# Will this change to a Trainium2 kernel pass its check?

The kernel runs 3 model parts in a row (gpt2xl, stablelm, starcoder3) on the 8 cores of one Trainium2 chip. It is written with Tile and Bass and kept as a source tree under src/, which a build step joins into one file. The check builds it, runs it in the instruction-level simulator with the race detector on, and compares the outputs with a reference. The source before the change passes.

## The change

~~~diff
--- a/src/common/norm.py
+++ b/src/common/norm.py
@@ -19,6 +19,7 @@
     g, lo, n = m.nc.gpsimd, mv.start_partition(), mv.shape[0]
     m.dve.wait(mark)
     m.pool.wait(m.dve.tick(m.nc.vector.tensor_scalar(mv[:, 1:2], mv[:, 1:2], eps, None, ALU.add)))
+    m.pool.settle()
     root = m.pool.tick(g.tensor_tensor(mv[:, 2:3], mv[:, 1:2], m.minus_half[lo:lo + n, :], ALU.pow))
     s.last(m.dve, mv)
     if bias:
--- a/src/gpt2xl/front.py
+++ b/src/gpt2xl/front.py
@@ -23,8 +23,8 @@
         w24, owned, b24 = loads.head24(m, s)
         x.append(owned)
         tables = head24.load_tables(m, s)
+        loads.bias_out(m, s)
         vectors.rest(m, s)
-        loads.mlp(m, s)
         g_a = None
         scaled, centred, turned, xhat_free, leave, used, cols = {}, {}, {}, {}, {}, 0, None
         for step in ORDER:
@@ -34,11 +34,13 @@
                 if b == 5:
                     pads.attention(m, s)
                     pads.head24(m, s)
+                    pads.later(m, s)
             elif step[0] == "C":
                 g_a = g_a or consts.turned(m, s, m.stage1, m.cols1, 0, 26, m.bank[4])
                 centred[b] = norm1.centre(m, s, b, scaled[b], xhat_free.get(b - 3))
                 if b == 5:
                     loads.out(m, s, centred[5])
+                    loads.mlp(m, s)
             elif step == "T6":
                 turned[b] = head24.turn(m, s, centred[b], m.xhat[0][0:96, :], m.bank[0:2], g_a)
             elif step[0] == "T":
--- a/src/schedule.py
+++ b/src/schedule.py
@@ -34,9 +34,8 @@
     attention.run_a(m, state)
     exchanges.scatter_mix(m, x, 0)
     with section(m, "own") as s:
+        project.residual(m, s)
         constants3.signed_sine(m, s)
-        pads.later(m, s)
-        project.residual(m, s)
     attention.run_b(m, state)
     exchanges.scatter_mix(m, x, 1)
     with section(m, "b_down") as s:
@@ -46,6 +45,7 @@
 def gpt2xl_middle(m, x):
     with section(m, "project") as s:
         mixT = project.turned(m, s, m.bank[0:2])
+        keys3.load(m, s, m.Kn, "k_past", m.pe.mark())
         pads.repeated(m, s)
         mark = project.multiply(m, s, mixT, m.bank[2:6])
         norm2.run(m, s, mark, m.bank[6:8] + m.bank[0:2])
@@ -157,8 +157,6 @@
     prologue(m)
     front.run(m)
     with section(m, "vectors") as s:
-        loads.bias_out(m, s)
-        keys3.load(m, s, m.Kn, "k_past")
         consts.turned(m, s, m.stage1c, m.cols1, 30, 33, m.bank[6])
         consts.turned(m, s, m.stage2, m.cols2, 0, 80, m.bank[7])
     phase(m, 5, [m.mixown, m.K24, m.V24], gpt2xl_attention)
~~~

## Review

The diff adds m.pool.settle() in src/common/norm.py between a vector add and a GpSimd power, and moves loads in src/gpt2xl/front.py. This look starts at the norm hunk: what do the lines around it wait for, and who reads mv?

~~~text
$ cat -n src/common/norm.py | sed -n '1,60p'
1	from concourse import mybir
2	ALU = mybir.AluOpType
3	ACT = mybir.ActivationFunctionType
4	def stats(m, s, src, chunks, st, mv, ready, again=0):
5	    nc, n = m.nc, len(chunks)
6	    m.dve.wait(*ready)
7	    for i, (a, size) in enumerate(chunks):
8	        mark = m.dve.tick(nc.vector.bn_stats(st[:, i, :], src[:, a:a + size]))
9	    return aggregate(m, s, st, mv, n, mark, again)
10	def aggregate(m, s, st, mv, n, mark, again=0):
11	    nc = m.nc
12	    m.dve.wait(mark)
13	    if again:
14	        m.dve.wait(m.dve.tick(nc.vector.tensor_copy(st[:, n:n + again, :], st[:, 0:again, :])))
15	    mark = m.dve.tick(nc.vector.bn_aggr(mv[:, 0:2], st[:, 0:n + again, :]))
16	    s.last(m.dve, st, mv)
17	    return mark
18	def scales(m, s, mv, eps, mark, bias=True):
19	    g, lo, n = m.nc.gpsimd, mv.start_partition(), mv.shape[0]
20	    m.dve.wait(mark)
21	    m.pool.wait(m.dve.tick(m.nc.vector.tensor_scalar(mv[:, 1:2], mv[:, 1:2], eps, None, ALU.add)))
22	    root = m.pool.tick(g.tensor_tensor(mv[:, 2:3], mv[:, 1:2], m.minus_half[lo:lo + n, :], ALU.pow))
23	    s.last(m.dve, mv)
24	    if bias:
25	        m.pool.wait(root)
26	        mark = m.pool.tick(g.tensor_scalar(mv[:, 3:4], mv[:, 0:1], mv[:, 2:3], -1.0, ALU.mult, ALU.mult))
27	    s.last(m.pool, mv, m.minus_half)
28	    return root, mark
29	def centred(m, s, line, out, src, mv, *ready):
30	    line.wait(*ready)
31	    if line is m.act:
32	        inst = m.nc.scalar.activation(out, src, ACT.Identity, bias=mv[:, 3:4], scale=mv[:, 2:3])
33	    else:
34	        inst = m.nc.vector.tensor_scalar(out, src, mv[:, 0:1], mv[:, 2:3], ALU.subtract, ALU.mult)
35	    mark = line.tick(inst)
36	    s.last(line, out, src, mv)
37	    return mark
~~~

Line 21 makes GpSimd wait for the vector add and line 22 raises mv to a power with m.minus_half; the lines do not show what settle does or who fills minus_half. Following settle from the diff and minus_half from line 22: where are both defined and used?

~~~text
$ grep -rnE 'settle|minus_half|pads\.later|def later|bias_out|loads\.mlp|keys3\.load|pads\.repeated|def mlp' src
src/schedule.py:38:        pads.later(m, s)
src/schedule.py:49:        pads.repeated(m, s)
src/schedule.py:59:        keys3.load(m, s, m.V3, "v_past")
src/schedule.py:114:        m.act.tick(m.nc.scalar.activation(m.warm, m.minus_half, mybir.ActivationFunctionType.Exp))
src/schedule.py:115:        s.last(m.act, m.warm, m.minus_half)
src/schedule.py:160:        loads.bias_out(m, s)
src/schedule.py:161:        keys3.load(m, s, m.Kn, "k_past")
src/common/norm.py:22:    root = m.pool.tick(g.tensor_tensor(mv[:, 2:3], mv[:, 1:2], m.minus_half[lo:lo + n, :], ALU.pow))
src/common/norm.py:27:    s.last(m.pool, mv, m.minus_half)
src/common/lines.py:18:    def settle(self):
src/common/tables.py:11:    m.minus_half = p("minus_half", "K", 1792, [128, 1], F32)
src/common/consts.py:14:    g.memset(m.minus_half, -0.5)
src/common/consts.py:16:    m.nc.scalar.activation(m.warm, m.minus_half, mybir.ActivationFunctionType.Exp)
src/gpt2xl/norm2.py:21:    m.pool.settle()
src/gpt2xl/project.py:6:    m.pool.settle()
src/gpt2xl/front.py:27:        loads.mlp(m, s)
src/gpt2xl/head24.py:47:        m.pool.settle()
src/gpt2xl/head24.py:49:        m.pool.settle()
src/gpt2xl/pads.py:7:    m.pool.settle()
src/gpt2xl/pads.py:10:    m.pool.settle()
src/gpt2xl/pads.py:13:    m.pool.settle()
src/gpt2xl/pads.py:18:    m.pool.settle()
src/gpt2xl/pads.py:21:    m.pool.settle()
src/gpt2xl/pads.py:23:    m.pool.settle()
src/gpt2xl/pads.py:26:def later(m, s):
src/gpt2xl/pads.py:27:    m.pool.settle()
src/gpt2xl/pads.py:32:    m.pool.settle()
src/gpt2xl/loads.py:26:def mlp(m, s):
src/gpt2xl/loads.py:31:def bias_out(m, s):
src/stablelm/down.py:22:    m.pool.settle()
~~~

settle is defined at src/common/lines.py:18, and minus_half is filled at src/common/consts.py:14. The diff moves pads.later into the front, and the grep puts it at src/gpt2xl/pads.py:26. Which tiles does later write, and what does it wait for before writing?

~~~text
$ cat -n src/gpt2xl/pads.py | sed -n '1,50p'
1	from src.gpt2xl import config as c
2	def first(m):
3	    for t in (*m.wqk, m.wv, m.w24, *m.hT, m.hTown):
4	        m.nc.gpsimd.memset(t[64:128, 12, :], 0.0)
5	def attention(m, s):
6	    g = m.nc.gpsimd
7	    m.pool.settle()
8	    for t in (*m.QT, *m.KTr):
9	        m.pool.tick(g.memset(t[64:128, :, :], 0.0))
10	    m.pool.settle()
11	    for t in m.KTr:
12	        m.pool.tick(g.memset(t[64:65, :, :], 1.0))
13	    m.pool.settle()
14	    m.pool.tick(g.memset(m.V[:, :, :, 64:65], 1.0))
15	    s.last(m.pool, m.V, *m.QT, *m.KTr)
16	def head24(m, s):
17	    g = m.nc.gpsimd
18	    m.pool.settle()
19	    for t in (m.K24, m.qT24):
20	        m.pool.tick(g.memset(t[64:128], 0.0))
21	    m.pool.settle()
22	    m.pool.tick(g.memset(m.K24[64:65, :, :], 1.0))
23	    m.pool.settle()
24	    m.pool.tick(g.memset(m.V24[:, :, 64:65], 1.0))
25	    s.last(m.pool, m.K24, m.qT24, m.V24)
26	def later(m, s):
27	    m.pool.settle()
28	    for t in (m.wo, m.wup):
29	        m.pool.tick(m.nc.gpsimd.memset(t[64:128, 12, :], 0.0))
30	    s.last(m.pool, m.wo, m.wup)
31	def repeated(m, s):
32	    m.pool.settle()
33	    src = m.wup[:, :, 768:800].unsqueeze(2).to_broadcast([128, c.KT, 4, 32])
34	    m.pool.tick(m.nc.gpsimd.tensor_copy(m.wup6.rearrange("p k (g n) -> p k g n", g=4), src))
35	    s.last(m.pool, m.wup, m.wup6)
~~~

The grep put settle at src/common/lines.py:18; the question of what it does is open. This look follows it: which counts does settle wait for, and how do wait, tick and mark keep GpSimd order?

~~~text
$ cat -n src/common/lines.py | sed -n '1,80p'
1	from contextlib import contextmanager
2	class Line:
3	    def __init__(self, m, name, engine, step=1):
4	        self.name, self.e, self.sem, self.step = name, engine, m.tc.alloc_semaphore("line_" + name), step
5	        self.n, self.seen, self.part = 0, {}, None
6	    def tick(self, inst):
7	        inst.then_inc(self.sem, self.step)
8	        self.n += self.step
9	        return self, self.n, self.part
10	    def wait(self, *marks):
11	        for mark in marks:
12	            if mark is None or mark[2] != self.part or self.seen.get(mark[0].name, 0) >= mark[1]:
13	                continue
14	            self.seen[mark[0].name] = mark[1]
15	            self.e.wait_ge(mark[0].sem, mark[1])
16	    def mark(self):
17	        return self, self.n, self.part
18	    def settle(self):
19	        self.wait(self.mark())
20	class Section:
21	    def __init__(self, m, serial):
22	        self.m, self.ends, self.serial = m, {}, serial
23	    def last(self, line, *tensors):
24	        for t in tensors:
25	            name = t.tensor.name
26	            self.ends.setdefault(name, [self.m.arena.whole[name], {}])[1][line.name] = (line, line.n)
27	    def fill(self, done):
28	        for t, by in self.ends.values():
29	            for line, n in by.values():
30	                done.setdefault((line.sem, n), []).append(t)
31	        for line in self.m.lines:
32	            if line.n:
33	                done.setdefault((line.sem, line.n), [])
34	@contextmanager
35	def section(m, name):
36	    done, s = {}, Section(m, m.sections)
37	    m.sections += 1
38	    for line in m.lines:
39	        line.n, line.seen, line.part = 0, {}, s.serial
40	    with m.tc.tile_critical(name=name, done=done):
41	        yield s
42	        s.fill(done)
43	def make(m):
44	    nc = m.nc
45	    m.sections = 0
46	    m.pe, m.act, m.dve, m.pool, m.sp = (
47	        Line(m, n, e) for n, e in (("pe", nc.tensor), ("act", nc.scalar), ("dve", nc.vector), ("pool", nc.gpsimd), ("sp", nc.sync)))
48	    m.lines = [m.pe, m.act, m.dve, m.pool, m.sp]
~~~

pads.later zeroes rows 64 to 127 of chunk 12 in wo and wup after settle, which makes GpSimd wait for its own last count in the section; later has no wait on another engine. The grep put mlp and bias_out in src/gpt2xl/loads.py. Which rows do the loads write, on which queue, and after which waits?

~~~text
$ cat -n src/gpt2xl/loads.py | sed -n '1,60p'
1	from concourse import bass
2	from src.common.stream import tiled
3	from src.gpt2xl import config as c
4	def x(m, s, b, by=None):
5	    return m.stream.load(s, m.xt[b], [(m.xt[b], m.ins["gpt2xl_x"][128 * b:128 * b + 128, :])], by=by)
6	def columns(m, s, dst, parts):
7	    todo = []
8	    for at, name, first, n in parts:
9	        cols = bass.ds(m.pid * 192 + first, n) if first < 1536 else slice(first, first + n)
10	        todo += tiled(dst[:, :, at:at + n], m.ins["gpt2xl_" + name][:, cols])
11	    return m.stream.load(s, dst, todo)
12	def qk(m, s, i):
13	    parts = ([(0, "w_q", 0, 128)], [(0, "w_k", 0, 128)], [(0, "w_q", 128, 64), (64, "w_k", 128, 64)])[i]
14	    return columns(m, s, m.wqk[i], parts)
15	def v(m, s):
16	    return columns(m, s, m.wv, [(0, "w_v", 0, 192)])
17	def head24(m, s):
18	    w = columns(m, s, m.w24, [(64 * i, name, 1536, 64) for i, name in enumerate(("w_q", "w_k", "w_v"))])
19	    parts = [(m.xown[16 * c.place(b):16 * c.place(b) + 16, :], m.ins["gpt2xl_x"][bass.ds(m.pid * 16 + 128 * b, 16), :]) for b in range(c.BLOCKS)]
20	    x = m.stream.load(s, m.xown, parts)
21	    parts = [(m.b24[:, 64 * i:64 * i + 64], m.ins["gpt2xl_" + name][1536:1600][None, :].partition_broadcast(96))
22	             for i, name in enumerate(("b_q", "b_k", "b_v"))]
23	    return w, x, m.stream.load(s, m.b24, parts)
24	def out(m, s, *after):
25	    m.stream.load(s, m.wo, tiled(m.wo, m.ins["gpt2xl_w_o"]), *after)
26	def mlp(m, s):
27	    m.stream.load(s, m.wup, tiled(m.wup, m.ins["gpt2xl_w_up"]))
28	    w = m.ins["gpt2xl_w_down"]
29	    m.stream.load(s, m.wdn, tiled(m.wdn, w[0:768, :]))
30	    m.stream.load(s, m.wdn6, [(m.wdn6[32 * n:32 * n + 32, :], w[768:800, 400 * n:400 * n + 400]) for n in range(4)])
31	def bias_out(m, s):
32	    m.stream.load(s, m.rowb, [(m.rowb, m.ins["gpt2xl_b_o"][None, :].partition_broadcast(96))])
33	def bias_down(m, s):
34	    m.stream.load(s, m.rowd, [(m.rowd, m.ins["gpt2xl_b_down"][None, :].partition_broadcast(96))])
~~~

The last grep showed loads.mlp at src/gpt2xl/front.py:27, which the diff moves below the step C branch, while pads.later goes into another branch. What is the ORDER of the steps, and which engines use which tiles in this section before and after both new places?

~~~text
$ cat -n src/gpt2xl/front.py | sed -n '1,75p'
1	from src.common import consts, warm
2	from src.common.lines import section
3	from src.gpt2xl import config as c
4	from src.gpt2xl import head24, loads, norm1, pads, qkv, vectors
5	ORDER = ("S0 S1 C0 S2 T0 C1 S3 T1 V0 C2 S4 T2 v0 V1 C3 S5 T3 v1 V2 C4 A0 v2 T4 C5 S6 A1 T5 C6 A2 T6 "
6	         "V3 v3 L V4 v4 B0 l V5 v5 B1 B2").split()
7	def start(m):
8	    m.pid = m.nc.sync.partition_id()
9	    with section(m, "start") as s:
10	        for b in range(3):
11	            loads.x(m, s, b, by=m.act)
12	def run(m):
13	    with section(m, "front") as s:
14	        x = [None] * 3
15	        w = {"V": loads.v(m, s)}
16	        x.append(loads.x(m, s, 3))
17	        bv = vectors.of_values(m, s)
18	        x.append(loads.x(m, s, 4))
19	        w["0"] = loads.qk(m, s, 0)
20	        x.append(loads.x(m, s, 5))
21	        stage = vectors.of_heads(m, s)
22	        w["1"], w["2"] = loads.qk(m, s, 1), loads.qk(m, s, 2)
23	        w24, owned, b24 = loads.head24(m, s)
24	        x.append(owned)
25	        tables = head24.load_tables(m, s)
26	        vectors.rest(m, s)
27	        loads.mlp(m, s)
28	        g_a = None
29	        scaled, centred, turned, xhat_free, leave, used, cols = {}, {}, {}, {}, {}, 0, None
30	        for step in ORDER:
31	            b = int(step[1:] or 0)
32	            if step[0] == "S":
33	                scaled[b] = norm1.statistics(m, s, b, x[b], centred.get(b - 2))
34	                if b == 5:
35	                    pads.attention(m, s)
36	                    pads.head24(m, s)
37	            elif step[0] == "C":
38	                g_a = g_a or consts.turned(m, s, m.stage1, m.cols1, 0, 26, m.bank[4])
39	                centred[b] = norm1.centre(m, s, b, scaled[b], xhat_free.get(b - 3))
40	                if b == 5:
41	                    loads.out(m, s, centred[5])
42	            elif step == "T6":
43	                turned[b] = head24.turn(m, s, centred[b], m.xhat[0][0:96, :], m.bank[0:2], g_a)
44	            elif step[0] == "T":
45	                turned[b], xhat_free[b] = norm1.turn(m, s, b, centred[b], g_a)
46	                if b == 0:
47	                    warm.keep(m, s, m.bank[7], 5)
48	            elif step[0] == "v":
49	                leave[b](bv)
50	            else:
51	                bank, used = m.bank[4 + used % 4], used + 1
52	                if step[0] == "V":
53	                    leave[b] = qkv.values(m, s, b, bank, w["V"], *turned[b])
54	                elif step == "L":
55	                    qkv24 = head24.project(m, s, bank, b24, w24, *turned[6])
56	                elif step == "l":
57	                    head24.split(m, s, bank, qkv24)
58	                else:
59	                    cols = cols or consts.turned(m, s, m.stage1b, m.cols1, 26, 3, bank, stage)
60	                    half = int(step[0] == "B")
61	                    ready = [mark for i in range(3) for mark in turned[3 * half + i]]
62	                    qkv.heads(m, s, b, half, bank, cols, w[step[1]], *ready)
63	        head24.masks(m, s, tables)
~~~

The pads and loads write wo, wup, the bias tile and Kn, and the diff loads Kn with keys3.load in project instead. Following the address arguments seen at src/common/tables.py:11: where are all tiles placed?

~~~text
$ grep -rnE ' = \(?p\(|p\("|region|def place|def load|\bKn\b' src
src/starcoder3/plan.py:3:def place(m):
src/starcoder3/plan.py:5:    m.KT3 = p("KT3", "A", 24576, [128, c.PAIRS, c.NJ, 128])
src/starcoder3/plan.py:6:    m.Kn = p("Kn", "E", 0, [128, c.PAIRS, c.NJ, 128])
src/starcoder3/plan.py:7:    m.V3 = p("V3", "E", 0, [128, c.PAIRS, c.NJ, 128])
src/starcoder3/plan.py:8:    m.y0odd = p("y0odd", "B", 16896, [64, 1600])
src/starcoder3/plan.py:9:    m.w3 = p("w3", "B", 20800, [128, c.KT, 448])
src/starcoder3/plan.py:10:    m.wo3 = p("wo3", "C", 0, [128, c.KT, 384])
src/starcoder3/plan.py:13:    m.y2 = p("y2", "E", 0, [24, 8, 384])
src/starcoder3/plan.py:14:    m.x3 = p("x3", "D", 8192, [24, c.D])
src/starcoder3/plan.py:15:    m.xhat3 = p("xhat3", "D", 14336, [24, 2048])
src/starcoder3/plan.py:16:    m.y3 = p("y3", "D", 0, [24, 384])
src/starcoder3/plan.py:17:    m.x3own = p("x3own", "D", 1024, [24, 384])
src/starcoder3/plan.py:18:    m.q3low = p("q3low", "H", 0, [24, 448], F32)
src/starcoder3/plan.py:19:    m.y3low = p("y3low", "H", 1792, [24, 384], F32)
src/starcoder3/plan.py:20:    m.mixc = p("mixc", "D", 18432, [128, 24, 24])
src/starcoder3/plan.py:22:    m.q3 = p("q3", "B", 0, [24, 448], F32)
src/starcoder3/plan.py:23:    m.q72 = p("q72", "B", 1792, [72, 128], F32)
src/starcoder3/plan.py:24:    m.kn = p("kn", "B", 2304, [3, 256], F32)
src/starcoder3/plan.py:25:    m.vn = p("vn", "B", 3328, [3, 256], F32)
src/starcoder3/plan.py:26:    m.vnb = p("vnb", "B", 4352, [3, 256])
src/starcoder3/plan.py:29:    m.qr = p("qr", "B", 5888, [72, 128])
src/starcoder3/plan.py:30:    m.kr = p("kr", "B", 6144, [3, 256])
src/starcoder3/plan.py:31:    m.qT3 = p("qT3", "B", 6656, [128, 72])
src/starcoder3/plan.py:32:    m.kT3 = p("kT3", "B", 6816, [128, 2, 3])
src/starcoder3/plan.py:34:    m.snb = p("snb", "B", 7328, [3, 72])
src/starcoder3/plan.py:35:    m.diag = p("diag", "B", 7488, [72, 72])
src/starcoder3/plan.py:36:    m.neg72 = p("neg72", "B", 7648, [72, 1], F32)
src/starcoder3/plan.py:37:    m.bo3w = p("bo3w", "B", 7680, [24, 384])
src/starcoder3/plan.py:38:    m.P3 = p("P3", "G", 0, [128, c.NJ, c.NS])
src/starcoder3/plan.py:39:    m.pnew = p("pnew", "G", 1600, [3, 72])
src/starcoder3/plan.py:40:    m.mixT3 = p("mixT3", "G", 1792, [128, 72])
src/starcoder3/plan.py:41:    m.rs = p("rs", "G", 1984, [128, 72], F32)
src/starcoder3/plan.py:42:    m.mixall = p("mixall", "G", 2304, [128, 8, 72])
src/starcoder3/plan.py:43:    m.b3w = p("b3w", "F", 17792, [24, 448])
src/starcoder3/plan.py:44:    m.gained3 = p("gained3", "D", 4096, [128, c.KT, 24], F32)
src/starcoder3/plan.py:45:    m.mv3 = p("mv3", "K", 2272, [24, 4], F32)
src/starcoder3/plan.py:46:    m.cosb = p("cosb", "K", 3040, [72, 64])
src/starcoder3/plan.py:47:    m.sinb = p("sinb", "K", 3168, [72, 64])
src/starcoder3/plan.py:48:    m.ss = p("ss", "K", 3296, [72, 2, 64], F32)
src/starcoder3/plan.py:49:    m.st3 = p("st3", "K", 1952, [24, 6, 6], F32)
(113 lines in all)
~~~

In src/gpt2xl/front.py S5 stands before C5 in ORDER, so pads.later would now zero part of wo and wup before loads.out, which waits on centred[5] at line 41. The location of those tiles was cut off. Which offsets do wo, wup, xt, xhat and rowb have under src/gpt2xl?

~~~text
$ grep -rnE 'p\(f?"|p\([a-z]|for . in range|def place|"A",|arena' src/gpt2xl
src/gpt2xl/norm1.py:16:    tiles = [(128 * k, c.krows(k)) for k in range(c.KT)]
src/gpt2xl/down.py:7:        for f in range(6):
src/gpt2xl/config.py:8:CHUNKS = [(n * 400, 400) for n in range(4)]
src/gpt2xl/config.py:11:def place(b):
src/gpt2xl/norm2.py:17:    ps = flip.transposes(m, s, m.xhat2, [(128 * k, c.krows(k)) for k in range(c.KT)], banks, 9, *ready)
src/gpt2xl/project.py:14:    ps = flip.transposes(m, s, flat, [(128 * k, 128) for k in range(12)], banks, 8)
src/gpt2xl/project.py:27:        pairs = [(m.mixT[:, k, :], m.wo[:, k, a:a + size]) for k in range(c.KT)]
src/gpt2xl/front.py:10:        for b in range(3):
src/gpt2xl/front.py:27:        loads.mlp(m, s)
src/gpt2xl/front.py:47:                    warm.keep(m, s, m.bank[7], 5)
src/gpt2xl/front.py:61:                    ready = [mark for i in range(3) for mark in turned[3 * half + i]]
src/gpt2xl/exchanges.py:8:    for h in range(2):
src/gpt2xl/head24.py:12:    ps = flip.transposes(m, s, xhat, [(128 * k, c.krows(k)) for k in range(c.KT)], banks, 8, mark)
src/gpt2xl/head24.py:16:    mark = gemm.chain(m, s, ps, bank, [(m.hTown[:, k, :], m.w24[:, k, :]) for k in range(c.KT)], *ready)
src/gpt2xl/head24.py:25:    for i in range(2):
src/gpt2xl/head24.py:35:    own = np.array([128 * ((p + 2) % 6) + a for p in range(6) for a in range(16)], np.float32)
src/gpt2xl/head24.py:38:    keys, queries, rows, index = (m.nc.inline_tensor(t, name) for t, name in zip(data, ("t_keys", "t_queries", "t_rows", "t_core")))
src/gpt2xl/head24.py:39:    marks = [m.stream.load(s, dst, [(dst, t[0:768][None, :].partition_broadcast(96))]) for dst, t in zip(m.tables, (keys, queries))]
src/gpt2xl/head24.py:55:    for n in range(2):
src/gpt2xl/head24.py:71:    for n in range(2):
src/gpt2xl/head24.py:74:        for r in range(4):
src/gpt2xl/head24.py:84:    for r in range(8):
src/gpt2xl/plan.py:1:from src.common.arena import F32
src/gpt2xl/plan.py:3:def place(m):
src/gpt2xl/plan.py:4:    p = m.arena.place
src/gpt2xl/plan.py:5:    m.hT = [p(f"hT{h}", "D", h * 9984, [128, c.KT, c.HALF]) for h in range(2)]
src/gpt2xl/plan.py:6:    m.h2T = [p(f"h2T{h}", "D", h * 9984, [128, 8, c.KT, 48]) for h in range(2)]
src/gpt2xl/plan.py:7:    m.recv = [p(f"recv{b}", "D", b * 3200, [128, c.D]) for b in range(c.BLOCKS)]
src/gpt2xl/plan.py:8:    m.wqk = [p(f"wqk{i}", "E", 3328 * i, [128, c.KT, 128]) for i in range(3)]
src/gpt2xl/plan.py:9:    m.wv = p("wv", "E", 9984, [128, c.KT, 192])
src/gpt2xl/plan.py:10:    m.w24 = p("w24", "E", 14976, [128, c.KT, 192])
src/gpt2xl/plan.py:11:    m.xt = [p(f"xt{b}", "A", 3200 * b, [128, c.D]) for b in range(c.BLOCKS)]
src/gpt2xl/plan.py:12:    m.xhat = [p(f"centred{i}", "F", 3072 + 3200 * i, [128, c.D]) for i in range(3)]
src/gpt2xl/plan.py:13:    m.PT = [p(f"PT{i}", "F", 7680 + 4608 * i, [128, 6, c.HALF]) for i in range(2)]
src/gpt2xl/plan.py:14:    m.mix = [p(f"mix{h}", "F", 16896 + 1536 * h, [128, 3, 192]) for h in range(2)]
src/gpt2xl/plan.py:15:    m.mixown = p("mixown", "F", 0, [96, 8, 192])
src/gpt2xl/plan.py:16:    m.mixT = p("mixT", "F", 4096, [128, c.KT, 96])
src/gpt2xl/plan.py:17:    m.xhat2 = p("xhat2", "F", 7680, [96, c.D])
src/gpt2xl/plan.py:18:    m.h2own = p("h2own", "F", 10880, [128, 2, c.KT, 48])
src/gpt2xl/plan.py:19:    m.part = [p(f"part{b}", "F", 3200 * b, [128, c.D]) for b in range(c.BLOCKS)]
(96 lines in all)
~~~

The grep placed xt0 to xt5 in region A at 3200 times the block and xhat in region F from 3072; the offsets of wo and wup were cut off. Reading src/gpt2xl/plan.py onward: which region and offset hold wo, wup, wup6, wdn and rowb, and what shares their bytes?

~~~text
$ cat -n src/gpt2xl/plan.py | sed -n '1,75p'
1	from src.common.arena import F32
2	from src.gpt2xl import config as c
3	def place(m):
4	    p = m.arena.place
5	    m.hT = [p(f"hT{h}", "D", h * 9984, [128, c.KT, c.HALF]) for h in range(2)]
6	    m.h2T = [p(f"h2T{h}", "D", h * 9984, [128, 8, c.KT, 48]) for h in range(2)]
7	    m.recv = [p(f"recv{b}", "D", b * 3200, [128, c.D]) for b in range(c.BLOCKS)]
8	    m.wqk = [p(f"wqk{i}", "E", 3328 * i, [128, c.KT, 128]) for i in range(3)]
9	    m.wv = p("wv", "E", 9984, [128, c.KT, 192])
10	    m.w24 = p("w24", "E", 14976, [128, c.KT, 192])
11	    m.xt = [p(f"xt{b}", "A", 3200 * b, [128, c.D]) for b in range(c.BLOCKS)]
12	    m.xhat = [p(f"centred{i}", "F", 3072 + 3200 * i, [128, c.D]) for i in range(3)]
13	    m.PT = [p(f"PT{i}", "F", 7680 + 4608 * i, [128, 6, c.HALF]) for i in range(2)]
14	    m.mix = [p(f"mix{h}", "F", 16896 + 1536 * h, [128, 3, 192]) for h in range(2)]
15	    m.mixown = p("mixown", "F", 0, [96, 8, 192])
16	    m.mixT = p("mixT", "F", 4096, [128, c.KT, 96])
17	    m.xhat2 = p("xhat2", "F", 7680, [96, c.D])
18	    m.h2own = p("h2own", "F", 10880, [128, 2, c.KT, 48])
19	    m.part = [p(f"part{b}", "F", 3200 * b, [128, c.D]) for b in range(c.BLOCKS)]
20	    m.QT = [p(f"QT{h}", "G", 2304 * h, [128, c.SLOTS, c.HALF]) for h in range(2)]
21	    m.KTr = [p(f"KTr{h}", "G", 4608 + 2304 * h, [128, c.SLOTS, c.HALF]) for h in range(2)]
22	    m.V = p("V", "G", 9216, [128, c.BLOCKS, c.SLOTS, 65])
23	    m.hid = [p(f"hid{h}", "G", 5376 * h, [128, 6, c.HALF]) for h in range(2)]
24	    m.hid6 = [p(f"hid6{h}", "G", 5376 * h + 4608, [128, c.HALF]) for h in range(2)]
25	    m.y0 = p("y0own", "G", 10752, [96, c.D])
26	    m.xres = p("xres", "H", 0, [96, c.D], F32)
27	    m.wo = p("wo", "A", 0, [128, c.KT, c.D])
28	    m.wup = p("wup", "B", 0, [128, c.KT, c.FF])
29	    m.wdn = p("wdn", "B", 20800, [128, 6, c.D])
30	    m.wdn6 = p("wdn6", "B", 40000, [128, 400])
31	    m.wup6 = p("wup6", "F", 13408, [128, c.KT, 128])
32	    m.rowd = p("rowd", "G", 10752, [96, c.D])
33	    m.stage1 = p("stage1", "H", 0, [26, 128])
34	    m.stage1b = p("stage1b", "H", 256, [3, 128])
35	    m.stage1c = p("stage1c", "H", 512, [33, 128])
36	    m.st = [p(f"st{i}", "K", at, [128, 4, 6], F32) for i, at in enumerate((2304, 2112))]
37	    m.mv = [p(f"mv{i}", "K", at, [128, 4], F32) for i, at in enumerate((2400, 2208))]
38	    m.mx = [p(f"mx{i}", "K", at, [128, 3, 2], F32) for i, at in enumerate((1760, 1824))]
39	    m.negm = p("negm", "K", 2432, [128, c.SLOTS, c.BLOCKS])
40	    m.rinv = [p(f"rinv{i}", "K", at, [128, 3], F32) for i, at in enumerate((2496, 2240))]
41	    m.bv = p("bv", "K", 2528, [128, 192])
42	    last_head(m, p)
43	def last_head(m, p):
44	    m.xown = p("xown", "C", 0, [96, c.D])
45	    m.rowb = p("rowb", "C", 3200, [96, c.D])
46	    m.hTown = p("hTown", "C", 6400, [128, c.KT, 96])
47	    m.b24 = p("b24", "C", 8896, [96, 192])
48	    m.qkv24 = p("qkv24", "C", 9280, [96, 192])
49	    m.kT24 = p("kT24", "C", 9664, [64, 96])
50	    m.tables = [p(f"table{i}", "C", 9856 + 3072 * i, [96, 768], F32) for i in range(2)]
51	    m.bounds = [p(f"bound{i}", "C", 16000 + 32 * i, [96, 1], F32) for i in range(4)]
52	    m.masks24 = [p(f"mask24{i}", "C", 16128 + 1536 * i, [96, 768]) for i in range(2)]
53	    m.K24 = p("K24", "C", 19200, [128, 8, 96])
54	    m.V24 = p("V24", "C", 20736, [96, 8, 65])
55	    m.qT24 = p("qT24", "C", 21792, [128, 96])
56	    m.P24 = p("P24", "C", 21984, [96, 8, 96])
57	    m.negm24 = p("negm24", "C", 23520, [96, 1])
58	    m.mx24 = p("mx24", "C", 23552, [96, 2], F32)
59	    m.rinv24 = p("rinv24", "C", 23584, [96, 1], F32)
60	    m.mix24 = p("mix24", "C", 23616, [96, 64])
~~~

wo chunk 12 starts at 38400 in region A if KT is 13 and D is 1600 at two bytes, and xt5 starts at 16000; rowb has C 3200, between xown at C 0 and hTown at C 6400. The earlier list put Kn and V3 both at E 0. From the diff's hunks in src/schedule.py: which sections read Kn and load V3?

~~~text
$ cat -n src/schedule.py | sed -n '20,80p'
20	    for dst, name in names:
21	        m.stream.load(s, dst, tiled(dst, m.ins[name]), *after)
22	def prologue(m):
23	    front.start(m)
24	    vectors.first(m)
25	    consts.make(m)
26	    scratch = m.mixT.rearrange("p k t -> p (k t)")
27	    consts.pick(m, scratch[:, 0:128].rearrange("p (r a) -> p r a", r=8))
28	    constants3.pick8(m, scratch[0:64, 128:192].rearrange("p (r a) -> p r a", r=8))
29	    constants3.make(m)
30	    pads.first(m)
31	def gpt2xl_attention(m, x):
32	    head24.gather(m, x)
33	    state = ({}, {}, {})
34	    attention.run_a(m, state)
35	    exchanges.scatter_mix(m, x, 0)
36	    with section(m, "own") as s:
37	        constants3.signed_sine(m, s)
38	        pads.later(m, s)
39	        project.residual(m, s)
40	    attention.run_b(m, state)
41	    exchanges.scatter_mix(m, x, 1)
42	    with section(m, "b_down") as s:
43	        loads.bias_down(m, s)
44	    with section(m, "head24") as s:
45	        head24.attend(m, s, m.bank[0:5])
46	def gpt2xl_middle(m, x):
47	    with section(m, "project") as s:
48	        mixT = project.turned(m, s, m.bank[0:2])
49	        pads.repeated(m, s)
50	        mark = project.multiply(m, s, mixT, m.bank[2:6])
51	        norm2.run(m, s, mark, m.bank[6:8] + m.bank[0:2])
52	    exchanges.gather_h2(m, x)
53	    with section(m, "keys") as s:
54	        norm2.with_bias(m, s)
55	        keys3.turn(m, s, m.bank[2:6])
56	def gpt2xl_up(m):
57	    def loads_of_the_next(mark):
58	        weights(m, s, [(m.wd2, "stablelm_w_down")], mark)
59	        keys3.load(m, s, m.V3, "v_past")
60	        hidden2.weights(m, s)
61	    with section(m, "up0") as s:
62	        up.run(m, s, 0, m.bank[0:4], loads_of_the_next)
63	    with section(m, "up1") as s:
64	        up.run(m, s, 1, m.bank[0:4])
65	def block(m, x, b, banks, before=None):
66	    with section(m, f"down{b}") as s:
67	        if before:
68	            before(s)
69	        down.run(m, s, b, banks)
70	    exchanges.scatter_part(m, x, b)
71	def gpt2xl_down(m, x):
72	    low, high = m.bank[0:4], m.bank[4:8]
73	    for b in range(3):
74	        block(m, x, b, (high, low)[b % 2])
75	    centred = {}
76	    def sums(s):
77	        mark = finish.run(m, s, (0, 1), low, c2.STATS, enter2.statistics(m, s))
78	        centred[0] = enter2.centre(m, s, mark)
79	    block(m, x, 3, low, sums)
80	    with section(m, "turn2") as s:
~~~

V3 is loaded inside up0, after the keys section that calls keys3.turn at line 55, and the diff puts the Kn load before line 49 in project; where Kn is read inside keys3.turn was not shown. src/gpt2xl/loads.py imports src.common.stream. How does stream.load order the moved loads, and which semaphores do they share?

~~~text
$ cat -n src/common/stream.py | sed -n '1,60p'
1	from src.common.lines import Line
2	RING = 8
3	class Stream:
4	    def __init__(self, m):
5	        self.m, self.n = m, 0
6	        self.slots = [Line(m, f"load{i}", None, step=16) for i in range(RING)]
7	        m.lines += self.slots
8	    def load(self, s, dst, parts, *after, reads=(), by=None):
9	        slot, line = self.slots[self.n % RING], by or self.m.sp
10	        self.n += 1
11	        if slot.n:
12	            line.wait(slot.mark())
13	        line.wait(*after)
14	        for to, src in parts:
15	            mark = slot.tick(line.e.dma_start(to, src))
16	        s.last(slot, dst, *reads)
17	        return mark
18	def tiled(dst, src):
19	    n, rest = divmod(src.shape[0], 128)
20	    parts = [(dst[:, 0:n, :], src[0:n * 128, :].rearrange("(k p) n -> p k n", p=128))]
21	    return parts + ([(dst[0:rest, n, :], src[n * 128:, :])] if rest else [])
~~~

stream.load waits for its own slot's last count at line 12, then its after marks, so wup would stand behind centred[5]; tiled writes only rows 0 to rest of the last chunk at line 21. pads.later leaves GpSimd increments that later waits may meet. Where does src tick or wait on GpSimd, and what do signed_sine and residual do there?

~~~text
$ grep -rnE 'pool\.(tick|wait)|line = m\.pool|def (signed_sine|residual)|norm\.scales|m\.xres\b' src
src/starcoder3/constants.py:5:def signed_sine(m, s):
src/starcoder3/constants.py:7:    m.pool.wait(m.pool.tick(g.tensor_scalar(m.ss[:, 0, :], m.sinb, -1.0, None, ALU.mult)))
src/starcoder3/constants.py:8:    m.pool.tick(g.tensor_copy(m.ss[:, 1, :], m.sinb))
src/starcoder3/enter.py:35:    root, _ = norm.scales(m, s, m.mv3, c.EPS, norm.aggregate(m, s, m.st3, m.mv3, 4, mark, again=2), bias=False)
src/starcoder3/enter.py:37:    m.pool.wait(ready)
src/starcoder3/enter.py:38:    whole = m.pool.tick(m.nc.gpsimd.tensor_copy(m.x3[:, 2048:3072], m.x3[:, 0:1024]))
src/starcoder3/rotary.py:30:    m.pool.tick(m.nc.gpsimd.tensor_copy(m.vnb, m.vn))
src/common/norm.py:21:    m.pool.wait(m.dve.tick(m.nc.vector.tensor_scalar(mv[:, 1:2], mv[:, 1:2], eps, None, ALU.add)))
src/common/norm.py:22:    root = m.pool.tick(g.tensor_tensor(mv[:, 2:3], mv[:, 1:2], m.minus_half[lo:lo + n, :], ALU.pow))
src/common/norm.py:25:        m.pool.wait(root)
src/common/norm.py:26:        mark = m.pool.tick(g.tensor_scalar(mv[:, 3:4], mv[:, 0:1], mv[:, 2:3], -1.0, ALU.mult, ALU.mult))
src/gpt2xl/norm1.py:8:    return norm.scales(m, s, mv, c.EPS, norm.stats(m, s, x, c.CHUNKS, st, mv, (loaded, mv_free)), bias=False)[0]
src/gpt2xl/norm2.py:10:    root, mark = norm.scales(m, s, mv, c.EPS, mark)
src/gpt2xl/norm2.py:11:    ready = [norm.centred(m, s, line, m.xhat2[:, a:b], m.xres[:, a:b], mv, one)
src/gpt2xl/norm2.py:13:    m.pool.wait(mark)
src/gpt2xl/norm2.py:14:    pad = m.pool.tick(m.nc.gpsimd.memset(m.h2own[64:128, :, 12, :], 0.0))
src/gpt2xl/norm2.py:22:    mark = m.pool.tick(m.nc.gpsimd.tensor_tensor(m.xres, m.xres, m.rowd, ALU.add))
src/gpt2xl/norm2.py:23:    s.last(m.pool, m.xres, m.rowd)
src/gpt2xl/project.py:5:def residual(m, s):
src/gpt2xl/project.py:7:    m.pool.tick(m.nc.gpsimd.tensor_tensor(m.xres, m.xown, m.rowb, ALU.add))
src/gpt2xl/project.py:8:    s.last(m.pool, m.xres, m.xown, m.rowb)
src/gpt2xl/project.py:11:    pad = m.pool.tick(nc.gpsimd.memset(m.mixT[64:128, 12, :], 0.0))
src/gpt2xl/project.py:29:        mark = m.dve.tick(nc.vector.tensor_tensor(m.xres[:, a:a + size], ps, m.xres[:, a:a + size], ALU.add))
src/gpt2xl/project.py:33:        mark = m.dve.tick(nc.vector.bn_stats(m.st[0][0:c.ROWS, n, :], m.xres[:, a:a + size]))
src/gpt2xl/project.py:34:    s.last(m.dve, m.xres, m.st[0])
src/gpt2xl/head24.py:45:    m.pool.wait(*ready)
src/gpt2xl/head24.py:48:        m.pool.tick(g.tensor_tensor(m.bounds[2 + i], m.bounds[0], m.bounds[1], op))
src/gpt2xl/head24.py:50:        m.pool.tick(g.tensor_scalar(m.masks24[i], m.tables[i], m.bounds[2 + i], NEVER, beyond, ALU.mult))
src/gpt2xl/plan.py:26:    m.xres = p("xres", "H", 0, [96, c.D], F32)
src/gpt2xl/finish.py:14:            out, x = m.y0[lo:lo + n, a:a + size], m.xres[lo:lo + n, a:a + size]
src/gpt2xl/finish.py:17:            s.last(m.dve, use[g].f32, m.xres, m.y0)
src/gpt2xl/pads.py:9:        m.pool.tick(g.memset(t[64:128, :, :], 0.0))
src/gpt2xl/pads.py:12:        m.pool.tick(g.memset(t[64:65, :, :], 1.0))
src/gpt2xl/pads.py:14:    m.pool.tick(g.memset(m.V[:, :, :, 64:65], 1.0))
src/gpt2xl/pads.py:20:        m.pool.tick(g.memset(t[64:128], 0.0))
src/gpt2xl/pads.py:22:    m.pool.tick(g.memset(m.K24[64:65, :, :], 1.0))
src/gpt2xl/pads.py:24:    m.pool.tick(g.memset(m.V24[:, :, 64:65], 1.0))
src/gpt2xl/pads.py:29:        m.pool.tick(m.nc.gpsimd.memset(t[64:128, 12, :], 0.0))
src/gpt2xl/pads.py:34:    m.pool.tick(m.nc.gpsimd.tensor_copy(m.wup6.rearrange("p k (g n) -> p k g n", g=4), src))
src/stablelm/down.py:23:    m.pool.tick(m.nc.gpsimd.memset(m.part2[2][64:128, :], 0.0))
(41 lines in all)
~~~

The grep showed signed_sine ticking GpSimd without settle before it, and residual ticking after a settle. With residual first, its count is 1 and the next 2, while the wait at src/starcoder3/constants.py:7 asks for 2, so both must finish. The release of xres at count 1 stays open. ORDER already runs S0 S1 C0 with two unsettled roots. Does the whole kernel hold?

## Verdict

1. The change moves the wo and wup padding to S5, the MLP loads to C5 behind centred[5], the rowb load into front, the Kn load into project, and residual before signed_sine; norm.scales gains a settle.
2. Memory: plan.py puts xt5 at A 16000, ending at 19200. Chunk 12 of wo starts at 12*1600*2 = 38400, so the early memset misses the blocks of x. Chunk 12 of wup starts at B 19200 and ends at 20800, where wdn starts. tiled writes rows 0 to 63 of that chunk and the pad rows 64 to 127. rowb at C 3200 to 6400 lies between xown and hTown.
3. Queue: loads.mlp stands behind loads.out, which waits for centred[5]. The lines read show no step of front that waits for wup or wdn, so no cycle was found.
4. Counts: the pads leave two GpSimd increments before the root of S6. The new settle at norm.py waits for both, and asks only for counts already issued.
5. Kn shares region E with wqk, wv and w24. Ordering across sections likely comes from the region release; neither it nor keys3.load was read, so this stays open.
6. The heaviest risk is the own section: residual ticks 1, signed_sine ticks 2 with no settle between, and xres is released at 1. Before, settle stood between them. The passing source already has S0 S1 C0 with roots 1 and 2 unsettled, so increments of one engine likely count as ordered. The release code was not read, so this also remains open, weighed as likely harmless.

Forecast: passes.

## The check

~~~text
tile_stack_gpt2xl_stablelm_starcoder3.py: 44 modules, 1662 lines
Relative error of output 0 in the simulator: 3.959e-03
Relative error of output 1 in the simulator: 5.571e-03
Relative error of output 2 in the simulator: 6.179e-03
1 passed
~~~

## What the pass rests on

The changed kernel passed, and the pass does not show which wait carried it. The early memset of wo misses the blocks of x, while Kn shares its offset in region E with wqk0; the orders of the counts are tried first. With the new settle in src/common/norm.py taken out, does the race detector still accept the root of S6 after the pads of S5?

The settle in src/common/norm.py makes GpSimd wait until the two memsets of pads.later, on wo and wup, have reached their count before the root of S6 is issued. Section.last in src/common/lines.py records that count as the end of wo and wup. Without the settle the increment of the root is likely unordered with those of the memsets, so a wait for the recorded count could be met by the root while a memset is unfinished. A semaphore race should be reported.

~~~diff
--- a/src/common/norm.py
+++ b/src/common/norm.py
@@ -19,7 +19,6 @@
     g, lo, n = m.nc.gpsimd, mv.start_partition(), mv.shape[0]
     m.dve.wait(mark)
     m.pool.wait(m.dve.tick(m.nc.vector.tensor_scalar(mv[:, 1:2], mv[:, 1:2], eps, None, ALU.add)))
-    m.pool.settle()
     root = m.pool.tick(g.tensor_tensor(mv[:, 2:3], mv[:, 1:2], m.minus_half[lo:lo + n, :], ALU.pow))
     s.last(m.dve, mv)
     if bias:
~~~

The build likely succeeds, and the run in the simulator likely stops with SemaphoreRace on the GpSimd line semaphore, at a wait for the recorded end of wo or wup.

~~~text
tile_stack_gpt2xl_stablelm_starcoder3.py: 44 modules, 1661 lines
E   concourse.bass_interp.WorkerRaceCondition: Worker process crashed during simulation: 1 (exit code 1), 2 (exit code 1), 3 (exit code 1), 4 (exit code 1), 5 (exit code 1), 6 (exit code 1), 7 (exit code 1), 8 (exit code 1)
E   Worker 1 raised bass_rust.RaceCondition: Serialization hazard (Pool instruction with Q7 core 0 writing SBUF partitions 64-79 then Pool instruction with Q7 core 4 writing SBUF partitions 64-79): the earlier instruction is Pool instruction #48 and engine Pool is only synchronized with Pool instructions through #46 when the current instruction issues; two Q7 cores both reading, or both writing, the same 16 SBUF partitions at the same time can corrupt data and hang the Pool engine (seen on trn2 hardware). Make the Pool engine wait for the earlier instruction's completion before it issues the current one.
E   Earlier instruction:
E   I-611 :  PL Memset out=[dt.bfloat16@timed_kernel/wup_155_set+675200:[[10400, 64], [1, 800]]] mode=Const constant=0  update:S[line_pool]++1 layer=timed_kernel
E   Current instruction:
E   I-738 :  PL TensorTensor wait:S[line_dve]>=59 out=[dt.float32@timed_kernel/mv0_165_set+2:[[4, 96], [1, 1]]] in=[dt.float32@timed_kernel/mv0_165_set+1:[[4, 96], [1, 1]], dt.float32@timed_kernel/minus_half_101_set:[[1, 96], [1, 1]]] op=AluOpType.pow  update:S[line_pool]++1 layer=timed_kernel
E   (The other workers' errors are in this exception's `raised`, and on stderr.)
1 failed
~~~

## Why

The changed kernel passes with the settle in scales (src/common/norm.py). pads.later now runs at S5, and its last memset writes wup from partition 64 on; the next root, at S6, writes mv0 on 96 partitions. The settle makes GpSimd wait on line_pool for that memset first. With only this settle removed, worker 1 raised RaceCondition, a serialization hazard: Q7 cores 0 and 4 both writing partitions 64-79. The runs do not isolate the moved loads or the swap in the own section.

The try slipped in its cause: it expected SemaphoreRace over the recorded count, but the detector named two Pool writes on the same partitions, in different tiles.

In these runs, the root after the wup memset failed without a completion wait between and held with one; before the change, pads.head24 likewise settled between its memsets from partition 64 and that of V24.

Read before the verdict: src/common/norm.py:1-60, src/gpt2xl/pads.py:1-50, src/common/lines.py:1-80, src/gpt2xl/loads.py:1-60, src/gpt2xl/front.py:1-75, src/gpt2xl/plan.py:1-75, src/schedule.py:20-80, src/common/stream.py:1-60.
